# Will this change to a Trainium2 kernel pass its check?

The kernel runs 3 model parts in a row (persimmon, moonl, qwen317) on the 8 cores of one Trainium2 chip. It is written with Tile and Bass and kept as a source tree under src/, which a build step joins into one file. The check builds it, runs it in the instruction-level simulator with the race detector on, and compares the outputs with a reference. The source before the change passes.

## The change

~~~diff
--- a/src/ending.py
+++ b/src/ending.py
@@ -1,6 +1,5 @@
 from src.common.warm import keep
 from src.moonl import middle, mlp, tail
-from src.moonl import plan as moonl_plan
 from src.moonl.config import HIDDEN_BLOCKS, WIDTH
 from src.qwen317 import attend, enter, finish, prepare, project
 from src.qwen317 import plan as qwen317_plan
@@ -25,23 +24,22 @@
         for i, fill in enumerate(left):
             fill(m.banks[2 + i % 2])()
         keep(job, m.banks[7], 10)
-        arrived = gate_up.blocks(0, range(1))
+        gate_up.blocks(0, range(1))
         own = middle.flip(job, 1, normed, m.banks[4:6])
         middle.split_tokens(job, normed)
     x.gather(m.group1[:], own[:])
-    with job.section():
-        moonl_plan.load_down(job, [arrived])
-        qwen317_plan.load_weights(job, [arrived])
     with job.section():
         gate_up.blocks(0, range(1, 3))
         normed = middle.norm_rows(job, middle.sum_rows(job, 2, m.ring(4, 5, 6, 7)))
         gated = gate_up.blocks(0, range(3, HIDDEN_BLOCKS))
         job.result([m.group0], [gated])
-        gated = gate_up.blocks(1, range(HIDDEN_BLOCKS))
+        arrived = gate_up.blocks(1, range(1))
+        gated = gate_up.blocks(1, range(1, HIDDEN_BLOCKS))
         job.result([m.group1], [gated])
         own = middle.flip(job, 2, normed, m.banks[4:6])
         enter.selections(job)
         prepare.tables(job)
+        qwen317_plan.load_weights(job, [arrived])
     x.gather(m.group2[:], own[:])
     x.stack_rows(m.splits[:].rearrange("p j n -> p (j n)"), m.split_rows[16:32].rearrange("p j n -> p (j n)"))
     down(4, 0, 1)
--- a/src/handover.py
+++ b/src/handover.py
@@ -1,5 +1,6 @@
 from src.common.attend import advance
 from src.moonl import attention, enter, project
+from src.moonl import plan as moonl_plan
 from src.moonl.config import HALVES, ORDER, WIDTH, rows
 from src.persimmon import mlp, tail
 from src.qwen317 import plan as qwen317_plan
@@ -78,5 +79,7 @@
         qwen317_plan.load_output(job, [full])
     with job.tc.If(job.rank < 1):
         x.store(job.outs[0], pages, range(len(pages)))
+    with job.section():
+        moonl_plan.load_down(job)
     return units, steps
 
--- a/src/moonl/plan.py
+++ b/src/moonl/plan.py
@@ -28,7 +28,7 @@
     put("wlift", (128, 3, 512), BF16, 69120, (4, 7))
     put("wgu", (128, 12, 1024), BF16, 73728, (5, 9))
     put("wo2", (128, 2, 1536), BF16, 98304, (5, 8))
-    put("wdn2", (128, 4, 1536), BF16, 139264, (9, 10))
+    put("wdn2", (128, 4, 1536), BF16, 139264, (8, 10))
     put("qnT", (128, 2, 5, 128), BF16, 151552, (7, 8))
     put("knT", (128, 2, 5, 128), BF16, 154112, (7, 8))
     put("hid2T", (128, 4, 5, 128), BF16, 151552, (9, 10))
@@ -101,9 +101,9 @@
         for i in range(2):
             ks = slice(6 * i, 6 * i + 6)
             job.wgu_marks.append(load(m.wgu[:, ks, 512 * j : 512 * j + 512], w[:, ks, :], after))
-def load_down(job, after):
+def load_down(job):
     m = job.mem
     job.touch(m.wdn2)
     w = job.ins["moonl_w_down"].rearrange("(k p) c -> p k c", p=128)
-    job.wdn2_marks = [job.stream.load(m.wdn2[:, k : k + 2, :], w[:, k : k + 2, :], after) for k in (0, 2)]
+    job.wdn2_marks = [job.stream.load(m.wdn2[:, k : k + 2, :], w[:, k : k + 2, :]) for k in (0, 2)]
 
--- a/src/persimmon/opening.py
+++ b/src/persimmon/opening.py
@@ -2,7 +2,7 @@
 from src.common.stream import Batch
 from src.persimmon import norm_in, plan
 from src.persimmon.qkv import project
-from src.persimmon.rotate import Rotation, clear, spread_rows
+from src.persimmon.rotate import Rotation, clear, ones, spread_rows
 from src.persimmon.rotate import tables as turn_tables
 class Opening:
     def __init__(self, job):
@@ -23,6 +23,7 @@
         plan.load_own_rows(job, 0, batches[0])
         self.own = [[b.landed()] for b in batches]
         norms.constants(job)
+        ones(job)
         job.v_marks, job.qkT_marks = [None] * 6, [None] * 6
         clear(job)
         self.entry, self.rotation, self.sets, self.full = norm_in.Entry(job), Rotation(job), {}, {}
--- a/src/persimmon/plan.py
+++ b/src/persimmon/plan.py
@@ -42,7 +42,7 @@
     put("small_rows", (1, 896), BF16, 184256, (0, 0))
     put("norm_cols16", (128, 2, 16), BF16, 179968, (0, 0))
     put("norm_cols", (128, 2, 16), F32, 180032, (0, 0))
-    put("qkv_bias", (128, 768), BF16, 195072, (0.5, 0.5))
+    put("qkv_bias", (128, 768), BF16, 190976, (0.5, 0.5))
     put("room_b", (128, 32), F32, 180416, (0, 0))
     put("normed1", (48, 2048), BF16, 173056, (0, 0))
     put("table32", (128, 608), F32, 181248, (0, 0))
@@ -62,7 +62,7 @@
     put("rows0", (48, 2048), BF16, 196608, (0, 11))
     put("rows1", (48, 2048), BF16, 200704, (0, 11))
     for t in range(6):
-        put(f"page{t}", (128, 2048), BF16, 106496 + 4096 * t if t < 4 else 139264 + 4096 * (t - 4), (7, 8))
+        put(f"page{t}", (128, 2048), BF16, 106496 + 4096 * t if t < 4 else 139264 + 4096 * (t - 4), (7, 7))
     put("table16", (128, 608), BF16, 204800, (0, 11))
     put("vec_cols", (128, 128), F32, 212032, (0, 11))
     put("bias_rows", (33, 2048), BF16, 206432, (1, 7))
--- a/src/persimmon/rotate.py
+++ b/src/persimmon/rotate.py
@@ -5,11 +5,13 @@
 Op, Act = mybir.AluOpType, mybir.ActivationFunctionType
 AX = mybir.AxisListType
 PARTS = ((slice(0, TURN), slice(TURN, 2 * TURN), -1.0), (slice(TURN, 2 * TURN), slice(0, TURN), 1.0))
+def ones(job):
+    job.touch(job.mem.ones)
+    job.ones_ready = job.V.tick(job.dve.memset(job.mem.ones[:], 1.0))
 def spread_rows(job, landed, angles_landed, banks):
     m, pe = job.mem, job.pe
     job.touch(m.ones, m.small_rows, m.qkv_bias, m.head_gain, *(b.pair for b in banks))
-    job.ones_ready = job.V.tick(job.dve.memset(m.ones[:], 1.0))
-    hold(pe, job.ones_ready, landed)
+    hold(pe, job.ones_ready, landed, *(b.free for b in banks))
     pe.matmul(banks[0].f32, m.ones[:1, :], m.small_rows[:, :512], start=True, stop=True)
     full = job.P.tick(pe.matmul(banks[1].f32[:, :384], m.ones[:1, :], m.small_rows[:, 512:], start=True, stop=True))
     hold(job.dve, full)
--- a/src/qwen317/prepare.py
+++ b/src/qwen317/prepare.py
@@ -12,6 +12,7 @@
     full = job.P.tick(last)
     dst = m.kcache[:, 2 * pair : 2 * pair + 2, :].rearrange("p b k -> p (b k)")
     def copy():
+        job.touch(m.kcache, bank.pair)
         hold(job.act if pair % 2 else job.dve, full)
         if pair % 2:
             bank.free = job.A.tick(job.act.activation(dst, bank.b16, mybir.ActivationFunctionType.Copy))
~~~

## Review

The diff adds a call ones(job) in src/persimmon/opening.py after norms.constants(job), moves qkv_bias to 190976 and adds bank waits in spread_rows. This look at lines 1 to 75 of src/persimmon/opening.py asks where spread_rows is called, with which banks, and what stands between the early memset and it.

~~~text
$ cat -n src/persimmon/opening.py | sed -n '1,75p'
1	from src.common import norms, tables
2	from src.common.stream import Batch
3	from src.persimmon import norm_in, plan
4	from src.persimmon.qkv import project
5	from src.persimmon.rotate import Rotation, clear, spread_rows
6	from src.persimmon.rotate import tables as turn_tables
7	class Opening:
8	    def __init__(self, job):
9	        m = self.mem = job.mem
10	        self.job, job.x_marks, job.wqkv_marks = job, [], [[], []]
11	        batches = [Batch(job, engine, f"own_rows{half}") for half, engine in enumerate((job.sp, job.act))]
12	        columns, self.rows, self.angles = (Batch(job, job.sp, f"{n}_landed") for n in ("columns", "rows", "angles"))
13	        job.act.preload_act_table_set("natural_log_exp_and_others")
14	        plan.load_own_rows(job, 1, batches[1])
15	        plan.load_tile(job, 0)
16	        plan.load_norm_columns(job, columns)
17	        tables.load(job)
18	        plan.load_projections(job, 0)
19	        plan.load_tile(job, 1)
20	        plan.load_projections(job, 1)
21	        plan.load_tile(job, 2)
22	        plan.load_rows(job, self.rows, self.angles)
23	        plan.load_own_rows(job, 0, batches[0])
24	        self.own = [[b.landed()] for b in batches]
25	        norms.constants(job)
26	        job.v_marks, job.qkT_marks = [None] * 6, [None] * 6
27	        clear(job)
28	        self.entry, self.rotation, self.sets, self.full = norm_in.Entry(job), Rotation(job), {}, {}
29	        self.flipped = self.entry.flipped
30	        self.entry.warm(m.banks[7])
31	        self.entry.stats(0)
32	        self.entry.root(0)
33	        tables.cast(job)
34	        norm_in.columns(job, columns.landed())
35	        self.entry.norm(0)
36	        self.enter(0)
37	        measured = norm_in.measure_own(job, self.own[1])
38	        self.entry.stats(1)
39	        normed = norm_in.norm_own(job, measured)
40	        self.entry.root(1)
41	        self.entry.norm(1)
42	        self.part(0, range(0, 8))
43	        job.touch(m.firstT1)
44	        marks, _ = norm_in.flip(job, m.normed1, norm_in.ROWS, m.firstT1, normed, m.banks[4:6])
45	        job.result([m.firstT1], marks)
46	    def spread(self, vectors):
47	        tables.vectors(self.job, vectors)
48	        spread_rows(self.job, self.rows.landed(), self.angles.landed(), self.banks(2))
49	        turn_tables(self.job)
50	    def arrange(self):
51	        marks = norm_in.arrange(self.job)
52	        plan.load_weights(self.job, marks[-2:])
53	        self.flipped.update(dict.fromkeys(range(3, 6), marks))
54	    def banks(self, t):
55	        return (self.mem.banks[t], self.mem.banks[3 + t]) if t < 3 else (self.mem.banks[1], self.mem.banks[3])
56	    def part(self, t, blocks):
57	        self.full[t] = project(self.job, t, self.flipped[t], *self.banks(t), blocks)
58	    def quarter(self, t, i):
59	        self.part(t, range(4 * i, 4 * i + 4))
60	    def begin(self, t):
61	        self.sets[t] = self.rotation.begin(t, self.full[t], *self.banks(t))
62	    def measure(self, t):
63	        self.rotation.measure(self.sets[t])
64	    def finish(self, t):
65	        self.rotation.finish(self.sets[t])
66	    def flip(self, t, bank):
67	        self.rotation.flip(t, self.sets[t], self.mem.banks[bank])
68	    def enter(self, t):
69	        self.entry.flip(t, self.mem.banks[6:8])
70	    def projections(self, vectors):
71	        e = self.entry
72	        e.stats(2)
73	        self.part(0, range(8, 16))
74	        self.enter(1)
75	        self.spread(vectors)
~~~

Line 48 passes banks(2), which line 55 makes banks[2] and banks[5]; line 44 has norm_in.flip use banks[4:6] shortly before. The new qkv_bias address and the page lifetimes are set in src/persimmon/plan.py. Which tiles have bytes between 190976 and 192512, and with which phases?

~~~text
$ cat -n src/persimmon/plan.py | sed -n '1,80p'
1	import concourse.bass as bass
2	from src.common import attend
3	from src.common.arena import BF16, F32
4	EIGHT = ("core_a", "core_b", "hbm")
5	SHARDS = {
6	    **{f"persimmon_w_{n}": (None, EIGHT) for n in ("q", "k", "v", "up")},
7	    **{f"persimmon_b_{n}": (EIGHT,) for n in ("q", "k", "v", "up")},
8	    **{f"persimmon_w_{n}": (EIGHT, None) for n in ("o", "down")},
9	}
10	VECTORS = [f"persimmon_{n}" for n in ("g_m", "b_m", "b_up")]
11	def place(mem):
12	    put = mem.place
13	    for t in range(3):
14	        put(f"input{t}", (128, 2048), BF16, 4096 * t, (0, 0))
15	    put("first1", (128, 8, 16, 48), BF16, 12288, (0, 0))
16	    put("gathered0", (128, 8, 16, 32), BF16, 24576, (1, 4))
17	    put("gathered1", (128, 8, 16, 16), BF16, 32768, (1, 4))
18	    put("gathered2", (128, 8, 16, 48), BF16, 36864, (1, 4))
19	    put("hT", (128, 16, 768), BF16, 24576, (0, 0))
20	    for i in range(6):
21	        put(f"recv{i}", (128, 2048), BF16, 4096 * i, (1, 11))
22	    put("wqkv", (128, 3, 16, 256), BF16, 49152, (0, 0))
23	    put("wup", (128, 16, 1024), BF16, 73728, (0, 4))
24	    put("wdn0", (128, 2, 2048), BF16, 106496, (3, 6))
25	    put("wdn1", (128, 6, 2048), BF16, 114688, (0, 6))
26	    put("qz", (128, 4, 768), BF16, 106496, (0, 2))
27	    put("wo", (128, 2, 2048), BF16, 139264, (0, 2))
28	    put("kT", (128, 2, 768), BF16, 147456, (1, 2))
29	    put("v", (128, 6, 256), BF16, 153600, (0, 2))
30	    put("hidT", (128, 8, 6, 128), BF16, 139264, (3, 6))
31	    for i in range(2):
32	        put(f"qk{i}", (128, 8, 64), F32, 156672 + 2048 * i, (0, 0))
33	        put(f"turned{i}", (128, 8, 64), F32, 160768 + 2048 * i, (0, 0))
34	        put(f"squares{i}", (128, 8, 64), F32, 164864 + 2048 * i, (0, 0))
35	        put(f"crossed{i}", (128, 8, 32), F32, 168960 + 1024 * i, (0, 0))
36	        put(f"qkr{i}", (128, 512), BF16, 171008 + 1024 * i, (0, 0))
37	        put(f"qk_sums{i}", (128, 16), F32, 180288 + 64 * i, (0, 1))
38	    put("turn_a", (128, 6, 2, 64), F32, 206432, (0.5, 0.5))
39	    put("turn_b", (128, 6, 2, 32), F32, 193536, (0.5, 0.5))
40	    put("angles", (128, 2, 6, 16), BF16, 177792, (0, 0))
41	    put("head_gain", (128, 2, 64), F32, 183744, (0, 0))
42	    put("small_rows", (1, 896), BF16, 184256, (0, 0))
43	    put("norm_cols16", (128, 2, 16), BF16, 179968, (0, 0))
44	    put("norm_cols", (128, 2, 16), F32, 180032, (0, 0))
45	    put("qkv_bias", (128, 768), BF16, 195072, (0.5, 0.5))
46	    put("room_b", (128, 32), F32, 180416, (0, 0))
47	    put("normed1", (48, 2048), BF16, 173056, (0, 0))
48	    put("table32", (128, 608), F32, 181248, (0, 0))
49	    put("vec_rows", (128, 128), BF16, 186048, (0, 0))
50	    put("base0", (49, 2048), BF16, 49152, (1, 2))
51	    put("res0", (48, 2048), F32, 156672, (1, 5))
52	    put("res1", (48, 2048), F32, 164864, (1, 7))
53	    for i in range(2):
54	        put(f"relu{i}", (128, 384), F32, 151552 + 1536 * i, (3, 4))
55	    attend.place(mem, "p_", 173056, (1, 2))
56	    for i in range(3):
57	        put(f"send{i}", (128, 2048), BF16, 181248 + 4096 * i, (1, 10))
58	    put("firstT1", (128, 16, 48), BF16, 195072, (0, 0))
59	    put("flipped0", (128, 16, 32), BF16, 193536, (1, 4))
60	    put("flipped1", (128, 16, 16), BF16, 194560, (1, 4))
61	    put("flipped2", (128, 16, 48), BF16, 195072, (1, 4))
62	    put("rows0", (48, 2048), BF16, 196608, (0, 11))
63	    put("rows1", (48, 2048), BF16, 200704, (0, 11))
64	    for t in range(6):
65	        put(f"page{t}", (128, 2048), BF16, 106496 + 4096 * t if t < 4 else 139264 + 4096 * (t - 4), (7, 8))
66	    put("table16", (128, 608), BF16, 204800, (0, 11))
67	    put("vec_cols", (128, 128), F32, 212032, (0, 11))
68	    put("bias_rows", (33, 2048), BF16, 206432, (1, 7))
69	    put("ones", (33, 128), BF16, 211776, (0, 7))
70	    put("room", (128, 32), F32, 210528, (0, 11))
71	    put("room2", (128, 32), F32, 210656, (0, 11))
72	    put("eps", (128, 2), F32, 210784, (0, 11))
73	def load_tile(job, t):
74	    x = getattr(job.mem, f"input{t}")
75	    job.touch(x)
76	    job.x_marks.append(job.stream.load(x[:], job.ins["persimmon_x"][128 * t : 128 * t + 128, :]))
77	def load_norm_columns(job, batch):
78	    m, ins = job.mem, job.ins
79	    job.touch(m.norm_cols16)
80	    for j, n in enumerate(("g_a", "b_a")):
~~~

The hold in spread_rows now names b.free of both banks given by opening.py line 48, and the memset of ones is moved out of it. What are the engine order, the touches and the later users of qkv_bias in src/persimmon/rotate.py?

~~~text
$ cat -n src/persimmon/rotate.py | sed -n '1,70p'
1	from concourse import mybir
2	from src.common.norms import inverse_root
3	from src.common.order import Ring, hold
4	from src.persimmon.config import EPS, HEAD, SCALE, TILES, TURN
5	Op, Act = mybir.AluOpType, mybir.ActivationFunctionType
6	AX = mybir.AxisListType
7	PARTS = ((slice(0, TURN), slice(TURN, 2 * TURN), -1.0), (slice(TURN, 2 * TURN), slice(0, TURN), 1.0))
8	def spread_rows(job, landed, angles_landed, banks):
9	    m, pe = job.mem, job.pe
10	    job.touch(m.ones, m.small_rows, m.qkv_bias, m.head_gain, *(b.pair for b in banks))
11	    job.ones_ready = job.V.tick(job.dve.memset(m.ones[:], 1.0))
12	    hold(pe, job.ones_ready, landed)
13	    pe.matmul(banks[0].f32, m.ones[:1, :], m.small_rows[:, :512], start=True, stop=True)
14	    full = job.P.tick(pe.matmul(banks[1].f32[:, :384], m.ones[:1, :], m.small_rows[:, 512:], start=True, stop=True))
15	    hold(job.dve, full)
16	    banks[0].free = job.V.tick(job.dve.tensor_copy(m.qkv_bias[:, :512], banks[0].f32))
17	    hold(job.act, full)
18	    job.act.activation(m.qkv_bias[:, 512:], banks[1].f32[:, :256], Act.Copy)
19	    gains = m.head_gain[:].rearrange("p j e -> p (j e)")
20	    banks[1].free = job.A.tick(job.act.activation(gains, banks[1].f32[:, 256:384], Act.Copy))
21	    job.spread_marks = [banks[0].free, banks[1].free]
22	    job.angles_landed = angles_landed
23	def tables(job):
24	    m, pool, G = job.mem, job.pool, job.G
25	    job.touch(m.turn_a, m.turn_b, m.angles, m.head_gain)
26	    hold(pool, *job.spread_marks, job.angles_landed)
27	    cos, sin = m.angles[:, 0], m.angles[:, 1]
28	    for j, scale in ((0, SCALE), (1, 1.0)):
29	        every = lambda cut: m.head_gain[:, j, cut].unsqueeze(1).broadcast_to([128, TILES, cut.stop - cut.start])
30	        rest = slice(2 * TURN, HEAD)
31	        for to, other, sign in PARTS:
32	            pool.tensor_tensor(m.turn_a[:, :, j, to], cos, every(to), Op.mult)
33	            last = G.tick(pool.tensor_tensor(m.turn_b[:, :, j, to], sin, every(other), Op.mult))
34	            hold(pool, last)
35	            last = G.tick(pool.tensor_scalar(m.turn_b[:, :, j, to], m.turn_b[:, :, j, to], sign * scale, None, Op.mult))
36	        last = G.tick(pool.tensor_copy(m.turn_a[:, :, j, rest], every(rest)))
37	        if scale != 1.0:
38	            hold(pool, last)
39	            last = G.tick(pool.tensor_scalar(m.turn_a[:, :, j, :], m.turn_a[:, :, j, :], scale, None, Op.mult))
40	    job.turn_ready = last
41	def clear(job):
42	    m = job.mem
43	    job.touch(m.qz)
44	    for half in range(2):
45	        other = slice(64 - 64 * half, 128 - 64 * half)
46	        job.q_cleared = job.G.tick(job.pool.memset(m.qz[other, half::2, :], 0.0))
47	        hold(job.pool, job.q_cleared)
48	class Scratch:
49	    def __init__(self, m, i):
50	        self.qk, self.turned, self.squares = (getattr(m, f"{n}{i}") for n in ("qk", "turned", "squares"))
51	        self.crossed, self.qkr, self.sums = (getattr(m, f"{n}{i}") for n in ("crossed", "qkr", "qk_sums"))
52	        self.squared = self.reduced = self.summed = self.flipped = self.ready = None
53	class Rotation:
54	    def __init__(self, job):
55	        self.job, self.sets = job, Ring([Scratch(job.mem, i) for i in range(2)])
56	    def begin(self, t, full, qk_bank, v_bank):
57	        job, m, s = self.job, self.job.mem, self.sets.next()
58	        dve, act, pool = job.dve, job.act, job.pool
59	        job.touch(m.qkv_bias, m.v, m.turn_a, m.turn_b, qk_bank.pair, v_bank.pair)
60	        job.touch(s.qk, s.turned, s.squares, s.crossed)
61	        hold(dve, full, s.squared, s.summed, *job.spread_marks)
62	        flat = s.qk[:].rearrange("p h e -> p (h e)")
63	        qk = qk_bank.free = job.V.tick(dve.tensor_tensor(flat, qk_bank.f32, m.qkv_bias[:, :512], Op.add))
64	        hold(act, qk, s.reduced)
65	        s.squared = job.A.tick(act.activation(s.squares[:], s.qk[:], Act.Square))
66	        v_bank.free = job.V.tick(dve.tensor_tensor(m.v[:, t, :], v_bank.f32[:, :256], m.qkv_bias[:, 512:], Op.add))
67	        job.v_marks[t] = v_bank.free
68	        four = lambda ap: ap.rearrange("p (j h) e -> p j h e", j=2)
69	        spread = lambda ap: ap.unsqueeze(2).broadcast_to([128, 2, 4, ap.shape[-1]])
70	        hold(pool, qk, job.turn_ready, s.ready)
~~~

qkv_bias now covers 190976 to 192512 and send2 in plan.py line 57 starts at 189440, from phase 1; base and page tiles depend on phases too. Which tiles in other files of src/ are placed from 170000 up, or in the arena through other calls?

~~~text
$ grep -rnE '(put|mem\.place|place)\(.*(1[789][0-9]{4}|20[0-9]{4}|21[0-9]{4}|base|at|start|offset)' src
src/qwen317/plan.py:18:    put("gain3", (32, 2, 128), BF16, 206432, (8, 11))
src/qwen317/plan.py:19:    put("angles3", (32, 2, 64), BF16, 206944, (8, 11))
src/qwen317/plan.py:20:    put("turn3", (32, 2, 2, 128), F32, 207200, (8, 11))
src/qwen317/plan.py:21:    put("pick", (32, 242), F32, 209248, (8, 11))
src/qwen317/plan.py:25:    put("width_gain3", (128, 16), BF16, 210216 // 32 * 32 + 32, (8, 11))
src/qwen317/plan.py:28:    put("y3", (128, 256), BF16, 177152, (11, 11))
src/qwen317/plan.py:29:    put("y2", (128, 256), BF16, 177664, (11, 11))
src/qwen317/plan.py:37:    put("stats3", (32, 16), F32, 136704, (11, 11))
src/moonl/plan.py:22:    put("latent0", (128, 8, 4, 48), BF16, 39936, (5, 7))
src/moonl/plan.py:23:    put("latent1", (128, 8, 4, 32), BF16, 43008, (5, 7))
src/moonl/plan.py:37:    attend.place(mem, "m_", 173056, (8, 8))
src/moonl/plan.py:38:    put("own0", (128, 12, 48), BF16, 193536, (5, 7))
src/moonl/plan.py:39:    put("ownlat0", (128, 4, 48), BF16, 194688, (5, 7))
src/moonl/plan.py:40:    put("own1", (128, 12, 32), BF16, 195072, (5, 7))
src/moonl/plan.py:41:    put("ownlat1", (128, 4, 32), BF16, 195840, (5, 7))
src/moonl/plan.py:42:    put("owngroup0", (128, 12, 32), BF16, 193536, (8, 10))
src/moonl/plan.py:43:    put("owngroup1", (128, 12, 16), BF16, 194304, (8, 10))
src/moonl/plan.py:44:    put("owngroup2", (128, 12, 32), BF16, 194688, (8, 10))
src/moonl/plan.py:47:    put("lat32", (48, 128), F32, 104448, (5, 7))
src/moonl/plan.py:48:    put("latn", (48, 512), BF16, 104960, (5, 7))
src/moonl/plan.py:49:    put("room3", (128, 8), F32, 210816, (5, 11))
src/moonl/plan.py:50:    put("own_angles", (48, 2, 2, 32), BF16, 210848, (1, 7))
src/moonl/plan.py:51:    put("angles2", (128, 2, 5, 32), BF16, 211104, (1, 7))
src/moonl/plan.py:52:    put("odd_flag", (128, 1), F32, 211744, (0, 8))
src/moonl/plan.py:54:    put("wide_angles", (128, 2, 5, 128), BF16, 176896, (5, 7))
src/moonl/plan.py:55:    put("latp", (128, 3, 5, 128), BF16, 173056, (7, 7))
src/moonl/plan.py:60:        put(f"yrows{name}", (rows, 1536), BF16, at, (10, 11))
src/moonl/plan.py:61:    put("split_rows", (32, 2, 1536), BF16, 173056, (9, 9))
src/common/arena.py:19:    def place(self, name, shape, dtype, at, phases):
src/common/attend.py:7:def place(mem, prefix, at, phases):
src/common/attend.py:9:        mem.place(f"{prefix}probs{i}", (128, 768), BF16, at + 1536 * i, phases)
src/common/attend.py:10:        mem.place(f"{prefix}probsT{i}", (128, 768), BF16, at + 3072 + 1536 * i, phases)
src/common/attend.py:11:        mem.place(f"{prefix}mixT{i}", (128, 256), BF16, at + 6144 + 512 * i, phases)
src/common/attend.py:12:    mem.place(f"{prefix}soft_room", (128, 8), F32, at + 7168, phases)
src/common/attend.py:64:            yield self.output(self.late_banks)
src/persimmon/plan.py:16:    put("gathered0", (128, 8, 16, 32), BF16, 24576, (1, 4))
src/persimmon/plan.py:17:    put("gathered1", (128, 8, 16, 16), BF16, 32768, (1, 4))
src/persimmon/plan.py:18:    put("gathered2", (128, 8, 16, 48), BF16, 36864, (1, 4))
src/persimmon/plan.py:36:        put(f"qkr{i}", (128, 512), BF16, 171008 + 1024 * i, (0, 0))
src/persimmon/plan.py:37:        put(f"qk_sums{i}", (128, 16), F32, 180288 + 64 * i, (0, 1))
(68 lines in all)
~~~

Tiles are placed with an offset and a pair of phases, through mem.place, defined in src/common/arena.py, from which the types are imported. How does src/common/arena.py treat offset and phase pair, and what becomes of page phases (7, 7)?

~~~text
$ cat -n src/common/arena.py | sed -n '1,80p'
1	from concourse import mybir
2	from src.common.order import Ring
3	F32, BF16 = mybir.dt.float32, mybir.dt.bfloat16
4	SIZE = {F32: 4, BF16: 2}
5	BASE = 16512
6	BYTES = 212736
7	class Bank:
8	    def __init__(self, pair, half):
9	        self.pair = pair
10	        self.f32 = pair[:, 512 * half : 512 * half + 512]
11	        self.b16 = self.f32.bitcast(BF16)
12	        self.free = None
13	class Arena:
14	    def __init__(self, nc):
15	        self.nc, self.placed, self.mem = nc, [], {}
16	        self.slab = nc.alloc_sbuf_tensor("slab", [128, BYTES], mybir.dt.uint8)
17	        self.pairs = [nc.alloc_psum_tensor(f"pair{i}", [128, 1024], F32) for i in range(4)]
18	        self.banks = [Bank(self.pairs[i // 2], i % 2) for i in range(8)]
19	    def place(self, name, shape, dtype, at, phases):
20	        size = SIZE[dtype]
21	        for n in shape[1:]:
22	            size *= n
23	        assert at % 32 == 0 and at + size <= BYTES, (name, at, size)
24	        for other, lo, hi, first, last in self.placed:
25	            apart = at >= hi or lo >= at + size or phases[0] > last or first > phases[1]
26	            assert apart, f"{name} at {at}+{size} meets {other} at {lo}..{hi}"
27	        self.placed.append((name, at, at + size, *phases))
28	        self.mem[name] = self.nc.alloc_sbuf_tensor_at(name, list(shape), dtype, offset=BASE + at)
29	        return self.mem[name]
30	    def __getattr__(self, name):
31	        return self.__dict__["mem"][name]
32	    def numbered(self, name, numbers):
33	        return [self.mem[f"{name}{i}"] for i in numbers]
34	    def ring(self, *numbers):
35	        return Ring(self.banks[i] for i in numbers)
~~~

Arena.place asserts apart placements by phase with inclusive ends, so page (7, 7) and wdn2 (8, 10) are separable by the check itself. Open hazards: bank 5 overwritten before the reader from norm_in.flip (opening.py line 44), since ones_ready was a late vector tick; qkv_bias over older users; wdn2 over live pages; job.touch of ones. What readers and free marks does src/persimmon/norm_in.py set?

~~~text
$ cat -n src/persimmon/norm_in.py | sed -n '1,80p'
1	from concourse import mybir
2	from src.common.flip import flip_rows
3	from src.common.norms import layer_stats, part_stats
4	from src.common.order import Ring, Slot, hold
5	from src.persimmon.config import BLOCKS, EPS
6	Op, Act = mybir.AluOpType, mybir.ActivationFunctionType
7	ROWS = 48
8	ON_ACT = (2, 5, 8, 11, 14)
9	def columns(job, landed):
10	    m = job.mem
11	    job.touch(m.norm_cols16, m.norm_cols)
12	    hold(job.dve, landed)
13	    job.norm_cols_ready = job.V.tick(job.dve.tensor_copy(m.norm_cols[:], m.norm_cols16[:]))
14	def measure_own(job, arrived):
15	    m, x = job.mem, job.mem.rows1
16	    job.touch(x, m.room)
17	    hold(job.dve, *arrived)
18	    last = part_stats(job, [(i, x[:, 512 * i : 512 * i + 512]) for i in range(4)], m.room[:ROWS, :])
19	    return layer_stats(job, last, EPS, m.room[:ROWS, :])
20	def norm_own(job, measured):
21	    m, (mean, scale, ready) = job.mem, measured
22	    job.touch(m.rows1, m.normed1, m.room)
23	    hold(job.dve, ready)
24	    return job.V.tick(job.dve.tensor_scalar(m.normed1[:], m.rows1[:], mean, scale, Op.subtract, Op.mult))
25	def flip(job, src, rows, out, normed, banks, each=None):
26	    m = job.mem
27	    job.touch(src, m.norm_cols)
28	    hold(job.dve, job.norm_cols_ready)
29	    hold(job.act, job.norm_cols_ready)
30	    block = lambda k: src[:].rearrange("p (c k) -> p k c", k=BLOCKS)[:, k, :]
31	    gain, bias = (lambda k: m.norm_cols[:, 0, k : k + 1]), (lambda k: m.norm_cols[:, 1, k : k + 1])
32	    return flip_rows(job, block, rows, BLOCKS, banks, out, gain, bias, (normed, job.tables_ready), each=each)
33	class Entry:
34	    def __init__(self, job):
35	        m = job.mem
36	        self.job, self.rooms, self.tile, self.flipped = job, Ring([Slot(m.room2), Slot(m.room_b)]), {}, {}
37	    def warm(self, bank):
38	        job, x = self.job, self.job.mem.input0
39	        job.touch(x, bank.pair)
40	        hold(job.pe, job.x_marks[0])
41	        for _ in range(8):
42	            last = job.pe.matmul(bank.f32, x[:, :128], x[:, :512], start=True, stop=True)
43	        self.warmed = job.P.tick(last)
44	    def stats(self, t):
45	        job, room, x = self.job, self.rooms.next(), getattr(self.job.mem, f"input{t}")
46	        job.touch(room.t, x)
47	        hold(job.dve, job.x_marks[t], room.free)
48	        self.tile[t] = x, room, part_stats(job, [(i, x[:, 512 * i : 512 * i + 512]) for i in range(4)], room.t[:])
49	    def root(self, t):
50	        x, room, last = self.tile[t]
51	        self.job.touch(room.t)
52	        self.tile[t] = x, room, layer_stats(self.job, last, EPS, room.t[:])
53	    def norm(self, t):
54	        job, act, dve = self.job, self.job.act, self.job.dve
55	        x, room, (mean, scale, ready) = self.tile[t]
56	        job.touch(x, room.t)
57	        hold(dve, ready, self.warmed)
58	        if t == 2:
59	            shifted = job.V.tick(dve.tensor_scalar(room.t[:, 28:29], mean, scale, -1.0, Op.mult, Op.mult))
60	            hold(act, shifted)
61	            room.free = job.A.tick(act.activation(x[:], x[:], Act.Identity, bias=room.t[:, 28:29], scale=scale))
62	        else:
63	            room.free = job.V.tick(dve.tensor_scalar(x[:], x[:], mean, scale, Op.subtract, Op.mult))
64	    def flip(self, t, banks):
65	        job, (x, room, _) = self.job, self.tile[t]
66	        job.touch(job.mem.hT)
67	        out = job.mem.hT[:, :, 128 * t : 128 * t + 128]
68	        self.flipped[t] = []
69	        flip(job, x, 128, out, room.free, banks, self.flipped[t])
70	def arrange(job):
71	    m, marks = job.mem, []
72	    src = m.first1
73	    job.touch(m.hT)
74	    for k in range(BLOCKS):
75	        dst = m.hT[:, k, 384:].rearrange("p (t r i) -> p r t i", t=3, r=8)
76	        part = src[:, :, k, :].rearrange("p r (t i) -> p r t i", i=16)
77	        if k in ON_ACT:
78	            marks.append(job.A.tick(job.act.activation(dst, part, Act.Copy)))
79	        else:
80	            marks.append(job.V.tick(job.dve.tensor_copy(dst, part)))
~~~

The moves of ones, qkv_bias and load_down rest on what touch, hold and flip do, all named in the diff or in opening.py and norm_in. Where in src/ are touch, hold and result defined, and which lines use ones, ones_ready, load_down, wdn2 marks, load_weights, pages and the flip function?

~~~text
$ grep -rnE 'def (touch|hold|result|flip|section|load|wait|tick)\b|ones_ready|m\.ones|load_down|wdn2|"page|\.flip\(job|qwen317_plan\.load_weights|norms\.constants' src
src/ending.py:29:        own = middle.flip(job, 1, normed, m.banks[4:6])
src/ending.py:33:        moonl_plan.load_down(job, [arrived])
src/ending.py:34:        qwen317_plan.load_weights(job, [arrived])
src/ending.py:42:        own = middle.flip(job, 2, normed, m.banks[4:6])
src/ending.py:56:        enter.flip(job, copies, flip_bank)
src/handover.py:29:        own, flipped = enter.flip(job, 0, m.entry_normed, normed, "moonl_g_a", m.banks[4:6])
src/handover.py:45:        own, flipped = enter.flip(job, 1, m.entry_normed, normed, "moonl_g_a", m.banks[4:6])
src/qwen317/enter.py:38:def flip(job, copies, bank):
src/moonl/mlp.py:38:    job.touch(m.hid2T, m.wdn2)
src/moonl/mlp.py:40:    weights = lambda k, cut: m.wdn2[:, k, cut]
src/moonl/mlp.py:41:    return partial_sums(job, banks, rows, HIDDEN_BLOCKS, weights, range(WIDTH // 512), out, (wait, *job.wdn2_marks))
src/moonl/plan.py:31:    put("wdn2", (128, 4, 1536), BF16, 139264, (9, 10))
src/moonl/plan.py:104:def load_down(job, after):
src/moonl/plan.py:106:    job.touch(m.wdn2)
src/moonl/plan.py:108:    job.wdn2_marks = [job.stream.load(m.wdn2[:, k : k + 2, :], w[:, k : k + 2, :], after) for k in (0, 2)]
src/moonl/enter.py:32:def flip(job, half, normed, ready, gain, banks):
src/moonl/middle.py:35:def flip(job, group, normed, banks):
src/moonl/program.py:18:        own = middle.flip(job, 0, middle.norm_rows(job, summed), m.banks[4:6])
src/schedule.py:14:    buffers += m.numbered("recv", range(6)) + m.numbered("page", range(6)) + m.numbered("leaf", range(5))
src/schedule.py:17:        persimmon_plan.load_down_rest(job, [mark])
src/common/stream.py:6:    def load(self, dst, src, after=()):
src/common/stream.py:17:    def load(self, dst, src):
src/common/tables.py:10:def load(job):
src/common/order.py:8:    def tick(self, inst):
src/common/order.py:14:def hold(engine, *marks):
src/common/job.py:24:    def section(self):
src/common/job.py:35:    def touch(self, *tensors):
src/common/job.py:40:    def result(self, tensors, marks):
src/common/attend.py:90:    def flip(self, u):
src/persimmon/norm_in.py:25:def flip(job, src, rows, out, normed, banks, each=None):
src/persimmon/norm_in.py:64:    def flip(self, t, banks):
src/persimmon/tail.py:8:    job.touch(res, m.ones, m.bias_rows)
src/persimmon/tail.py:9:    hold(job.pe, job.bias_row_marks[1], job.ones_ready)
src/persimmon/tail.py:10:    bias = m.ones[32:33, :], m.bias_rows[32:33, :]
src/persimmon/tail.py:17:    return [(getattr(m, f"page{t}"), getattr(m, f"rows{t // 3}")[16 * (t % 3) : 16 * (t % 3) + 16, :]) for t in range(TILES)]
src/persimmon/opening.py:25:        norms.constants(job)
src/persimmon/opening.py:44:        marks, _ = norm_in.flip(job, m.normed1, norm_in.ROWS, m.firstT1, normed, m.banks[4:6])
src/persimmon/opening.py:66:    def flip(self, t, bank):
src/persimmon/plan.py:65:        put(f"page{t}", (128, 2048), BF16, 106496 + 4096 * t if t < 4 else 139264 + 4096 * (t - 4), (7, 8))
src/persimmon/plan.py:106:def load_down_rest(job, after):
(54 lines in all)
~~~

norm_in.flip passes banks[4:6] to flip_rows, imported in norm_in.py line 2 from src/common/flip.py, with norm_cols waits; it does not itself set a free mark. Does flip_rows store bank.free for the reader of bank 5, and on which engine?

~~~text
$ cat -n src/common/flip.py | sed -n '1,40p'
1	from concourse import mybir
2	from src.common.order import hold
3	Op, Act = mybir.AluOpType, mybir.ActivationFunctionType
4	def flip_rows(job, block, rows, blocks, banks, out, gain, bias=None, wait=(), keep=slice(None), each=None):
5	    pe, half, marks = job.pe, (blocks + 1) // 2, []
6	    runs = lambda ap: ap.rearrange("p (j i) -> p j i", i=16)
7	    job.touch(job.mem.table16)
8	    hold(pe, *wait)
9	    for which, bank in enumerate(banks):
10	        ks = range(half) if which == 0 else range(half, blocks)
11	        job.touch(bank.pair)
12	        hold(pe, bank.free)
13	        for at, k in enumerate(ks):
14	            last = pe.transpose(bank.b16[:, rows * at : rows * at + rows], block(k), job.ident[:rows, :rows])
15	        full = job.P.tick(last)
16	        hold(job.dve if which else job.act, full)
17	        for at, k in enumerate(ks):
18	            piece, dst = runs(bank.b16[:, rows * at : rows * at + rows])[:, keep], runs(out[:, k, :])
19	            if which == 0:
20	                last = job.act.activation(dst, piece, Act.Identity, bias=bias(k) if bias else 0.0, scale=gain(k))
21	            elif bias:
22	                last = job.dve.tensor_scalar(dst, piece, gain(k), bias(k), Op.mult, Op.add)
23	            else:
24	                last = job.dve.tensor_scalar(dst, piece, gain(k), None, Op.mult)
25	            if each is not None or at == len(ks) - 1:
26	                bank.free = (job.V if which else job.A).tick(last)
27	            if each is not None:
28	                each.append(bank.free)
29	        marks.append(bank.free)
30	    return marks, full
~~~

Yes: lines 25 to 26 tick bank 5 on vector after its last reader and store it in bank.free, so the new hold covers that drain. src/common/job.py line 24 defines section and line 35 touch. What do they order between tiles at the same bytes, such as page4 and wdn2, and for ones touched early?

~~~text
$ cat -n src/common/job.py | sed -n '1,75p'
1	from contextlib import contextmanager
2	from src.common.arena import Arena
3	from src.common.exchange import Exchange
4	from src.common.order import Clock, hold
5	from src.common.stream import Stream
6	class Job:
7	    def __init__(self, tc, ins, outs):
8	        self.tc, self.nc, self.ins, self.outs = tc, tc.nc, ins, outs
9	        nc = tc.nc
10	        self.pe, self.dve, self.act, self.pool, self.sp = nc.tensor, nc.vector, nc.scalar, nc.gpsimd, nc.sync
11	        self.P, self.V, self.A, self.G = (Clock(tc, f"{n}_count") for n in ("pe", "dve", "act", "pool"))
12	        self.mem = Arena(nc)
13	        self.early, self.late = tc.alloc_semaphore("section_open"), tc.alloc_semaphore("section_result")
14	        self.stream = Stream(self, depth=12)
15	        self.exchange = Exchange(self)
16	        self.rank_on_act, self._rank = self.act.partition_id(), None
17	        self.done, self.results, self.sends = None, [], 0
18	    @property
19	    def rank(self):
20	        if self._rank is None:
21	            self._rank = self.sp.partition_id()
22	        return self._rank
23	    @contextmanager
24	    def section(self):
25	        self.done, self.results = {(self.early, 1): [], (self.late, 1): []}, []
26	        with self.tc.tile_critical(done=self.done):
27	            self.pe.nop().then_inc(self.early, 1)
28	            yield
29	            hold(self.pool, *self.results)
30	            self.pool.nop().then_inc(self.late, 1)
31	        self.done = None
32	    def send_rows(self):
33	        self.sends = self.sends % 3 + 1
34	        return getattr(self.mem, f"send{self.sends - 1}")
35	    def touch(self, *tensors):
36	        listed = self.done[self.early, 1]
37	        for t in tensors:
38	            if all(t.name != x.name for x in listed):
39	                listed.append(t[:])
40	    def result(self, tensors, marks):
41	        self.done[self.late, 1] += [t[:] for t in tensors]
42	        self.results += marks
~~~

A touched tensor is listed under the early mark, which pe.nop raises at section open, and results under the late one; touch gives no order inside a section, so a load that follows a use in its own section has to get its order from a mark. That leaves the ending hazard open: Qwen weights now load in the big section after group 1's first block. How do the surrounding lines of src/ending.py order gate_up, gathers, flips and down?

~~~text
$ cat -n src/ending.py | sed -n '1,64p'
1	from src.common.warm import keep
2	from src.moonl import middle, mlp, tail
3	from src.moonl import plan as moonl_plan
4	from src.moonl.config import HIDDEN_BLOCKS, WIDTH
5	from src.qwen317 import attend, enter, finish, prepare, project
6	from src.qwen317 import plan as qwen317_plan
7	def fillers(job):
8	    job.key_marks = [None] * 8
9	    return [lambda bank, pair=pair: prepare.flip_keys(job, pair, bank) for pair in range(8)]
10	def run(job, attended, left):
11	    m, x = job.mem, job.exchange
12	    banks, sum_banks, flip_bank = m.ring(0, 1, 2, 3), m.ring(6, 7), m.banks[4]
13	    gate_up = mlp.GateUp(job)
14	    def down(*tiles):
15	        for t in tiles:
16	            out = job.send_rows()
17	            with job.section():
18	                copies, _ = mlp.down(job, t, out, banks, gate_up.ready)
19	                job.result([out], copies)
20	            if t == 4:
21	                x.stack_rows(m.recv5[:, :WIDTH], out[112:128, :WIDTH])
22	            x.scatter(getattr(m, f"recv{t}")[:, :WIDTH], out[:, :WIDTH])
23	    with job.section():
24	        normed = middle.norm_rows(job, middle.sum_rows(job, 1, sum_banks))
25	        for i, fill in enumerate(left):
26	            fill(m.banks[2 + i % 2])()
27	        keep(job, m.banks[7], 10)
28	        arrived = gate_up.blocks(0, range(1))
29	        own = middle.flip(job, 1, normed, m.banks[4:6])
30	        middle.split_tokens(job, normed)
31	    x.gather(m.group1[:], own[:])
32	    with job.section():
33	        moonl_plan.load_down(job, [arrived])
34	        qwen317_plan.load_weights(job, [arrived])
35	    with job.section():
36	        gate_up.blocks(0, range(1, 3))
37	        normed = middle.norm_rows(job, middle.sum_rows(job, 2, m.ring(4, 5, 6, 7)))
38	        gated = gate_up.blocks(0, range(3, HIDDEN_BLOCKS))
39	        job.result([m.group0], [gated])
40	        gated = gate_up.blocks(1, range(HIDDEN_BLOCKS))
41	        job.result([m.group1], [gated])
42	        own = middle.flip(job, 2, normed, m.banks[4:6])
43	        enter.selections(job)
44	        prepare.tables(job)
45	    x.gather(m.group2[:], own[:])
46	    x.stack_rows(m.splits[:].rearrange("p j n -> p (j n)"), m.split_rows[16:32].rearrange("p j n -> p (j n)"))
47	    down(4, 0, 1)
48	    with job.section():
49	        gated = gate_up.blocks(2, range(HIDDEN_BLOCKS))
50	        job.result([m.group2], [gated])
51	        copies = enter.pick(job, m.recv5, m.splits, banks)
52	        qwen317_plan.load_values(job, [gated])
53	    down(2)
54	    with job.section():
55	        prepare.clear(job, [attended])
56	        enter.flip(job, copies, flip_bank)
57	        job.act.preload_act_table_set("natural_log_exp_and_others")
58	        enter.measure(job, copies)
59	        read = project.project(job, m.banks[5])
60	    down(3)
61	    with job.section():
62	        finish.clear(job, [read])
63	        scored = attend.scores(job, m.banks[6], flip_bank)
64	        softened = attend.soften(job, m.banks[6], scored)
~~~

The diff moves qwen317_plan.load_weights and gives it the mark of blocks(1, range(1)) where it had the mark of blocks(0, range(1)). Which tiles does load_weights in src/qwen317/plan.py write, at what bytes, with which phases, and does any of its tiles lie inside 139264 to 151552 in phase 8?

~~~text
$ cat -n src/qwen317/plan.py | sed -n '1,80p'
1	import numpy as np
2	from src.common.arena import BF16, F32
3	EIGHT = ("core_a", "core_b", "hbm")
4	SHARDS = {
5	    **{f"qwen317_w_{n}": (None, EIGHT) for n in "qkv"},
6	    **{f"qwen317_{n}_past": (None, EIGHT, None, None) for n in "kv"},
7	    "qwen317_w_o": (EIGHT, None),
8	}
9	def place(mem):
10	    put = mem.place
11	    put("kcache", (128, 16, 512), BF16, 49152, (8, 11))
12	    put("wqkv3", (128, 16, 512), BF16, 106496, (9, 10))
13	    put("wo3", (128, 2, 2048), BF16, 65536, (8, 11))
14	    put("spread_o", (128, 2, 8, 128), BF16, 106496, (11, 11))
15	    put("vcache", (128, 16, 4, 128), BF16, 73728, (10, 11))
16	    put("spread_q", (128, 16, 32), BF16, 98304, (10, 11))
17	    put("spread_p", (128, 4, 16, 32), BF16, 99328, (10, 11))
18	    put("gain3", (32, 2, 128), BF16, 206432, (8, 11))
19	    put("angles3", (32, 2, 64), BF16, 206944, (8, 11))
20	    put("turn3", (32, 2, 2, 128), F32, 207200, (8, 11))
21	    put("pick", (32, 242), F32, 209248, (8, 11))
22	    put("place3", (32, 240), BF16, 138624, (9, 11))
23	    put("twice3", (128, 2, 32), BF16, 139104, (9, 11))
24	    put("x3", (32, 2048), BF16, 122880, (10, 11))
25	    put("width_gain3", (128, 16), BF16, 210216 // 32 * 32 + 32, (8, 11))
26	    put("partials3", (128, 8, 1, 256), BF16, 33792, (11, 11))
27	    put("squares3", (32, 2048), BF16, 126976, (11, 11))
28	    put("y3", (128, 256), BF16, 177152, (11, 11))
29	    put("y2", (128, 256), BF16, 177664, (11, 11))
30	    put("h3T", (128, 16, 32), BF16, 131072, (11, 11))
31	    put("qk3", (32, 2, 128), F32, 132096, (11, 11))
32	    put("v3", (32, 128), F32, 133120, (11, 11))
33	    put("turned3", (32, 2, 128), F32, 133632, (11, 11))
34	    put("crossed3", (32, 2, 128), F32, 134656, (11, 11))
35	    put("junk3", (32, 128), F32, 135680, (11, 11))
36	    put("qkr3", (32, 2, 128), BF16, 136192, (11, 11))
37	    put("stats3", (32, 16), F32, 136704, (11, 11))
38	    put("p3", (32, 512), BF16, 136768, (11, 11))
39	    put("mix3", (32, 128), F32, 137792, (11, 11))
40	    put("mixr3", (32, 128), BF16, 138304, (11, 11))
41	def load_keys(job, after):
42	    m = job.mem
43	    job.touch(m.kcache)
44	    src = job.ins["qwen317_k_past"].rearrange("b o (p j) e -> p (b o) (j e)", j=4)
45	    job.kcache_marks = [job.stream.load(m.kcache[:, 4 * i : 4 * i + 4, :], src[:, 4 * i : 4 * i + 4], after) for i in range(4)]
46	def load_values(job, after):
47	    m = job.mem
48	    job.touch(m.vcache)
49	    src = job.ins["qwen317_v_past"].rearrange("b o (p j) e -> p (b o) j e", j=4)
50	    job.vcache_marks = [job.stream.load(m.vcache[:, 4 * i : 4 * i + 4], src[:, 4 * i : 4 * i + 4], after) for i in range(4)]
51	def load_weights(job, after):
52	    m, load = job.mem, job.stream.load
53	    job.touch(m.wqkv3)
54	    job.wqkv3_marks = []
55	    for n, at, width in (("q", 0, 256), ("k", 256, 128), ("v", 384, 128)):
56	        w = job.ins[f"qwen317_w_{n}"].rearrange("(p k) c -> p k c", k=16)
57	        job.wqkv3_marks.append(load(m.wqkv3[:, :, at : at + width], w, after))
58	def load_output(job, after):
59	    job.touch(job.mem.wo3)
60	    wo = job.ins["qwen317_w_o"].rearrange("(k p) c -> p k c", p=128)
61	    job.wo3_mark = job.stream.load(job.mem.wo3[:], wo, after)
62	def load_small(job, after):
63	    m, ins, load = job.mem, job.ins, job.stream.load
64	    job.touch(m.gain3, m.angles3, m.pick, m.width_gain3)
65	    job.small3_marks = [load(m.width_gain3[:], ins["qwen317_g_a"].rearrange("(p k) -> p k", k=16), after)]
66	    for j, n in enumerate(("g_qn", "g_kn")):
67	        g = ins[f"qwen317_{n}"].rearrange("(o c) -> o c", o=1).broadcast_to([32, 128])
68	        job.small3_marks.append(load(m.gain3[:, j, :], g, after))
69	    for j, n in enumerate(("cos", "sin")):
70	        job.small3_marks.append(load(m.angles3[:, j, :], ins[f"qwen317_{n}"].broadcast_to([32, 64]), after))
71	    table, rows = np.zeros((32, 242), np.float32), np.arange(32)
72	    table[rows, rows % 2] = 1.0
73	    table[rows, 2 + 112 + rows // 2] = 0.5
74	    pick = job.nc.inline_tensor(table, name="pick")
75	    job.small3_marks.append(load(m.pick[:], pick[:, :], after))
~~~

The diff widens wdn2 to phases (8, 10) and drops its after mark, and Arena.place refuses placements that meet both in bytes and in phases. Which moonl tiles of src/moonl/plan.py lie inside 139264 to 151552 in phase 8, and which tiles lie where the Qwen weights land?

~~~text
$ cat -n src/moonl/plan.py | sed -n '8,87p'
8	    "moonl_w_lift": (None, FOUR),
9	    "moonl_w_o": (FOUR, None),
10	    "moonl_w_gate": (None, EIGHT),
11	    "moonl_w_up": (None, EIGHT),
12	    "moonl_w_down": (EIGHT, None),
13	}
14	VECTORS = [f"moonl_{n}" for n in ("g_a", "g_c", "g_m")]
15	def place(mem):
16	    put = mem.place
17	    put("tokens0", (128, 8, 12, 48), BF16, 24576, (5, 7))
18	    put("tokens1", (128, 8, 12, 32), BF16, 33792, (5, 7))
19	    put("group0", (128, 8, 12, 32), BF16, 24576, (8, 9))
20	    put("group1", (128, 8, 12, 16), BF16, 30720, (8, 9))
21	    put("group2", (128, 8, 12, 32), BF16, 33792, (8, 9))
22	    put("latent0", (128, 8, 4, 48), BF16, 39936, (5, 7))
23	    put("latent1", (128, 8, 4, 32), BF16, 43008, (5, 7))
24	    put("v2", (128, 5, 256), BF16, 45056, (7, 8))
25	    put("krT", (128, 5, 128), BF16, 47616, (7, 8))
26	    put("wq2", (128, 12, 384), BF16, 49152, (4, 7))
27	    put("wkv", (128, 12, 448), BF16, 58368, (4, 7))
28	    put("wlift", (128, 3, 512), BF16, 69120, (4, 7))
29	    put("wgu", (128, 12, 1024), BF16, 73728, (5, 9))
30	    put("wo2", (128, 2, 1536), BF16, 98304, (5, 8))
31	    put("wdn2", (128, 4, 1536), BF16, 139264, (9, 10))
32	    put("qnT", (128, 2, 5, 128), BF16, 151552, (7, 8))
33	    put("knT", (128, 2, 5, 128), BF16, 154112, (7, 8))
34	    put("hid2T", (128, 4, 5, 128), BF16, 151552, (9, 10))
35	    put("res20", (48, 1536), F32, 156672, (8, 11))
36	    put("res21", (32, 1536), F32, 164864, (8, 11))
37	    attend.place(mem, "m_", 173056, (8, 8))
38	    put("own0", (128, 12, 48), BF16, 193536, (5, 7))
39	    put("ownlat0", (128, 4, 48), BF16, 194688, (5, 7))
40	    put("own1", (128, 12, 32), BF16, 195072, (5, 7))
41	    put("ownlat1", (128, 4, 32), BF16, 195840, (5, 7))
42	    put("owngroup0", (128, 12, 32), BF16, 193536, (8, 10))
43	    put("owngroup1", (128, 12, 16), BF16, 194304, (8, 10))
44	    put("owngroup2", (128, 12, 32), BF16, 194688, (8, 10))
45	    put("entry_normed", (48, 1536), BF16, 156672, (6, 7))
46	    put("middle_normed", (48, 1536), BF16, 130048, (8, 9))
47	    put("lat32", (48, 128), F32, 104448, (5, 7))
48	    put("latn", (48, 512), BF16, 104960, (5, 7))
49	    put("room3", (128, 8), F32, 210816, (5, 11))
50	    put("own_angles", (48, 2, 2, 32), BF16, 210848, (1, 7))
51	    put("angles2", (128, 2, 5, 32), BF16, 211104, (1, 7))
52	    put("odd_flag", (128, 1), F32, 211744, (0, 8))
53	    put("qrz", (128, 2, 5, 128), BF16, 122880, (7, 8))
54	    put("wide_angles", (128, 2, 5, 128), BF16, 176896, (5, 7))
55	    put("latp", (128, 3, 5, 128), BF16, 173056, (7, 7))
56	    put("qt", (128, 384), F32, 135424, (7, 7))
57	    put("qx", (128, 384), F32, 136960, (7, 7))
58	    put("qraw", (128, 384), BF16, 138496, (7, 7))
59	    for name, rows, at in (("00", 32, 103424), ("11", 32, 46080), ("21", 16, 173056), ("20", 48, 178176)):
60	        put(f"yrows{name}", (rows, 1536), BF16, at, (10, 11))
61	    put("split_rows", (32, 2, 1536), BF16, 173056, (9, 9))
62	    put("splits", (128, 2, 1536), BF16, 39936, (9, 11))
63	    for t in range(5):
64	        put(f"leaf{t}", (128, 1536), BF16, {0: 24576, 1: 27648, 4: 30720, 2: 139264, 3: 142336}[t], (10, 11) if t in (0, 1, 4) else (11, 11))
65	    for i in range(2):
66	        put(f"turn2_{i}", (128, 5, 128), F32, 125440 + 2560 * i, (7, 7))
67	        put(f"silu{i}", (128, 384), F32, 162816 + 8192 * i, (9, 10))
68	def load_projections(job, after):
69	    m, ins, load = job.mem, job.ins, job.stream.load
70	    job.touch(m.wq2, m.wkv, m.wlift, m.angles2, m.own_angles, m.odd_flag)
71	    odd = job.rank % 2
72	    by_block = lambda name: ins[f"moonl_{name}"].rearrange("(k p) c -> p k c", p=128)
73	    job.wkv_mark = load(m.wkv[:], by_block("w_kv"), after)
74	    job.wq2_marks = []
75	    for h in range(2):
76	        for first, width, at in ((0, 128, 128 * h), (128, 64, 256 + 64 * h)):
77	            src = by_block("w_q")[:, :, bass.ds(odd * 192 + (192 * h + first), width)]
78	            job.wq2_marks.append(load(m.wq2[:, :, at : at + width], src, after))
79	    job.wlift_mark = load(m.wlift[:], by_block("w_lift")[:, :, bass.ds(odd * 256, 512)], after)
80	    job.angle2_marks = []
81	    for j, n in enumerate(("cos", "sin")):
82	        src = ins[f"moonl_{n}"]
83	        job.angle2_marks.append(load(m.angles2[:, j], src.rearrange("(t p) c -> p t c", p=128)))
84	        for t in range(5):
85	            half, at = t // 3, 16 * (t % 3)
86	            own = src[bass.ds(job.rank * 16 + 128 * t, 16), :]
87	            job.angle2_marks.append(load(m.own_angles[at : at + 16, half, j, :], own))
~~~

The lines read show page tiles 0 to 5 as the only phase 7 placements in these files that meet the bytes of wqkv3 or wdn2, and phase 8 free there once pages end at 7. They did not show src/handover.py, src/common/stream.py or src/common/exchange.py. The question now is whether the changed kernel passes the check.

## Verdict

1. The change moves the ones memset earlier, moves qkv_bias, and loads wdn2 and wqkv3 at other points.
2. Banks: ones_ready was a vector tick after norm_in.flip, so it covered bank 5's vector drain. spread_rows gets banks 2 and 5 (opening.py 48, 55). flip.py 25-26 stores the last vector reader of bank 5 in bank.free, and the new hold waits for it. Closed for bank 5; earlier uses of bank 2 were not traced.
3. qkv_bias takes 190976 to 192512. In the plan lines read, send2 (189440, phases 1 to 10) meets it and nothing of phase 0 does. res0 and base0, placed over qk0 and wqkv from phase 1, make it likely that sends come after the rotations. The order itself was not read, so this is open but weighed low.
4. wdn2 takes 139264 to 151552. Pages 4 and 5 lie there, now to phase 7, so the assertion at arena.py 24-26 finds no phase overlap. touch lists wdn2 at section open, which likely waits for the page stores in handover.py; that file was not read.
5. wqkv3 takes 106496 to 122880, clear of middle_normed (130048) and wgu (73728 to 98304). arrived comes from gate_up in the same section and needs group1, gathered before it at line 31. No cycle is seen.
6. The stream slots were not read. This weighs most and likely comes out as ordered waits. The kernel likely passes.

Forecast: passes.

## The check

~~~text
tile_stack_persimmon_moonl_qwen317.py: 43 modules, 2246 lines
Relative error of output 0 in the simulator: 3.856e-03
Relative error of output 1 in the simulator: 5.331e-03
Relative error of output 2 in the simulator: 5.058e-03
1 passed
~~~

## What the pass rests on

The check passed, which leaves open why. Without b.free the matmul into bank 5 would need another wait between the flip's vector drain and spread_rows; opening.py line 47 calls tables.vectors just before. Does src/common/tables.py make the tensor engine wait on a vector tick later than that drain?

~~~text
$ cat -n src/common/tables.py | sed -n '1,60p'
1	import numpy as np
2	from src.common.arena import BF16, F32
3	from src.common.order import hold
4	from src.common.stream import Batch
5	P = 128
6	OUT_OF_SIGHT = -1e30
7	SEL = 80
8	SWAP = 2 * P + 2 * SEL + 16
9	OWN = SWAP + P
10	def load(job):
11	    table = np.zeros((P, OWN + 48), np.float32)
12	    table[:, :P] = np.eye(P)
13	    table[:, P : 2 * P] = np.where(np.arange(P)[:, None] >= np.arange(P)[None, :], 0.0, OUT_OF_SIGHT)
14	    table[np.arange(P), 2 * P + SEL + np.arange(P) % 16] = 1.0
15	    table[np.arange(P), SWAP + (np.arange(P) ^ 32)] = 1.0
16	    table[:48, OWN:], table[48, OWN:] = np.eye(48), 1.0
17	    source = job.nc.inline_tensor(table, name="tables")
18	    batch = Batch(job, job.sp, "tables_landed")
19	    batch.load(job.mem.table32[:], source[:, :])
20	    job.table_landed = batch.landed()
21	def cast(job):
22	    m = job.mem
23	    job.touch(m.table32, m.table16)
24	    hold(job.dve, job.table_landed)
25	    job.tables_ready = job.V.tick(job.dve.tensor_copy(m.table16[:], m.table32[:]))
26	    job.ident = m.table16[:, :P]
27	    job.causal = m.table16[:, P : 2 * P]
28	def adder(job, tile, rows):
29	    start = 2 * P + SEL - 16 * tile
30	    return job.mem.table16[:, start : start + rows]
31	def own(job, rows):
32	    return job.mem.table16[:49, OWN : OWN + rows]
33	def swap(job):
34	    return job.mem.table16[:, SWAP : SWAP + P]
35	def vectors(job, names):
36	    m, at, first = job.mem, 0, {}
37	    job.touch(m.vec_rows)
38	    batch = Batch(job, job.sp, "vectors_landed")
39	    for name in names:
40	        src = job.ins[name]
41	        n = src.shape[0] // P
42	        batch.load(m.vec_rows[at : at + n, :], src.rearrange("(n p) -> n p", p=P))
43	        first[name], at = at, at + n
44	    job.vec_first, job.vec_count, job.vec_landed = first, at, batch.landed()
45	def columns(job, bank):
46	    m, n = job.mem, job.vec_count
47	    job.touch(m.vec_rows, m.vec_cols, bank.pair)
48	    hold(job.pe, job.tables_ready, job.vec_landed, bank.free)
49	    flipped = job.P.tick(job.pe.transpose(bank.b16[:, :n], m.vec_rows[:n, :], job.ident[:n, :n]))
50	    hold(job.dve, flipped)
51	    bank.free = job.cols_ready = job.V.tick(job.dve.tensor_copy(m.vec_cols[:, :n], bank.b16[:, :n]))
52	def column(job, name, k):
53	    at = job.vec_first[name] + k
54	    return job.mem.vec_cols[:, at : at + 1]
~~~

The function hold, imported in rotate.py line 3 from src/common/order.py, takes bank marks that may still be None, and Clock gives the ticks. How does src/common/order.py skip None?

~~~text
$ cat -n src/common/order.py | sed -n '1,50p'
1	from typing import NamedTuple
2	class Mark(NamedTuple):
3	    sem: object
4	    n: int
5	class Clock:
6	    def __init__(self, tc, name):
7	        self.sem, self.n = tc.alloc_semaphore(name), 0
8	    def tick(self, inst):
9	        inst.then_inc(self.sem, 1)
10	        self.n += 1
11	        return Mark(self.sem, self.n)
12	    def last(self):
13	        return Mark(self.sem, self.n)
14	def hold(engine, *marks):
15	    for m in marks:
16	        if m is not None:
17	            engine.wait_ge(m.sem, m.n)
18	class Ring:
19	    def __init__(self, items):
20	        self.items, self.k = list(items), 0
21	    def next(self):
22	        self.k += 1
23	        return self.items[(self.k - 1) % len(self.items)]
24	class Slot:
25	    def __init__(self, t):
26	        self.t, self.free = t, None
~~~

opening.py lines 70 to 75 show projections run after __init__, with part(0, range(8, 16)) and enter(1) on the tensor engine first. Which holds on pe stand in src/?

~~~text
$ grep -rnE 'projections\(|Opening\(|hold\(pe|hold\(job\.pe|\.spread\(|def project' src
src/qwen317/project.py:6:def project(job, bank):
src/qwen317/project.py:9:    hold(pe, job.h3_ready, bank.free, *job.wqkv3_marks)
src/qwen317/enter.py:17:    hold(pe, job.turn3_ready)
src/qwen317/enter.py:21:        hold(pe, bank.free)
src/qwen317/enter.py:41:    hold(pe, bank.free, *copies)
src/qwen317/finish.py:21:    hold(pe, mixed, job.wo3_mark, bank.free)
src/qwen317/finish.py:33:    hold(pe, bank.free, job.turn3_ready)
src/qwen317/prepare.py:8:    hold(pe, bank.free, job.kcache_marks[pair // 2])
src/qwen317/attend.py:14:    hold(pe, job.qk3_ready, flip_bank.free)
src/qwen317/attend.py:22:    hold(pe, flip_bank.free, bank.free, *job.key_marks)
src/qwen317/attend.py:45:    hold(pe, softened, flip_bank.free)
src/qwen317/attend.py:56:    hold(pe, flip_bank.free, bank.free, *job.vcache_marks)
src/qwen317/attend.py:67:    hold(pe, ready, flip_bank.free)
src/qwen317/attend.py:70:    flip_bank.free = V.tick(finish.spread(job, flip_bank.b16[:, :ROWS]))
src/moonl/mlp.py:16:        hold(pe, *job.wgu_marks)
src/moonl/mlp.py:21:                hold(pe, bank.free)
src/moonl/project.py:19:        hold(pe, job.widened, bank.free)
src/moonl/project.py:41:        hold(pe, bank.free)
src/moonl/project.py:56:        hold(pe, *job.wq2_marks)
src/moonl/project.py:70:        hold(pe, copied, swapped.free)
src/moonl/project.py:103:        hold(pe, job.wlift_mark, *self.moved)
src/moonl/project.py:115:            hold(pe, bank.free)
src/moonl/plan.py:68:def load_projections(job, after):
src/moonl/enter.py:44:    hold(pe, *flipped, job.wkv_mark, bank.free)
src/moonl/enter.py:67:    hold(pe, ready, flip_bank.free)
src/schedule.py:18:        moonl_plan.load_projections(job, [mark])
src/common/flip.py:8:    hold(pe, *wait)
src/common/flip.py:12:        hold(pe, bank.free)
src/common/products.py:6:    hold(pe, *wait)
src/common/products.py:10:        hold(pe, bank.free)
src/common/warm.py:5:        hold(job.pe, job.tables_ready, bank.free)
src/common/tables.py:48:    hold(job.pe, job.tables_ready, job.vec_landed, bank.free)
src/common/fold.py:11:        hold(pe, bank.free)
src/common/attend.py:70:        hold(pe, *(b.free for b in u.banks), *self.view.score_marks(u.tile))
src/common/attend.py:98:        hold(pe, ready, u.bank.free)
src/common/attend.py:109:        hold(pe, u.bank.free, *view.value_marks(u.tile))
src/common/attend.py:111:            hold(pe, self.mix_bank.free)
src/common/attend.py:128:        hold(pe, mixed, bank.free, *view.out_marks)
src/persimmon/norm_in.py:40:        hold(job.pe, job.x_marks[0])
src/persimmon/tail.py:9:    hold(job.pe, job.bias_row_marks[1], job.ones_ready)
(57 lines in all)
~~~

tables.vectors (lines 35 to 44) adds no tensor wait, and hold skips None marks, so that route does not cover bank 5's drain. The grep did show src/schedule.py, a sequencing file. Does it put a section boundary between the opening's flip and projections?

~~~text
$ cat -n src/schedule.py | sed -n '1,60p'
1	from src import ending, handover
2	from src.moonl import plan as moonl_plan
3	from src.moonl import program as moonl_program
4	from src.persimmon import plan as persimmon_plan
5	from src.persimmon import program as persimmon_program
6	from src.qwen317 import plan as qwen317_plan
7	VECTORS = persimmon_plan.VECTORS + moonl_plan.VECTORS
8	def run(job):
9	    persimmon_plan.place(job.mem)
10	    moonl_plan.place(job.mem)
11	    qwen317_plan.place(job.mem)
12	    m = job.mem
13	    buffers = [m.gathered0, m.gathered1, m.gathered2, m.tokens0, m.tokens1, m.latent0, m.latent1, m.partials3]
14	    buffers += m.numbered("recv", range(6)) + m.numbered("page", range(6)) + m.numbered("leaf", range(5))
15	    buffers += m.numbered("group", range(3)) + [m.splits]
16	    def begun(mark):
17	        persimmon_plan.load_down_rest(job, [mark])
18	        moonl_plan.load_projections(job, [mark])
19	    def raised(mark):
20	        moonl_plan.load_gate_up(job, [mark])
21	        moonl_plan.load_attention(job, [mark])
22	    with job.tc.manual_schedule():
23	        opened = persimmon_program.opening(job, VECTORS)
24	        with job.exchange.block([t[:] for t in buffers], sends=39):
25	            persimmon_program.attention_and_up(job, *opened, begun, raised)
26	            units, steps = handover.down_and_entry(job)
27	            units.fillers = ending.fillers(job)
28	            moonl_program.attention_and_middle(job, steps)
29	            ending.run(job, units.read, units.fillers)
~~~

Those lines show opening called before the exchange block, but no section boundary between flip and projections, so that question stays open. The patch drops the bank waits in spread_rows alone. Does the check then report the unordered access to bank 5?

The hold on b.free in spread_rows guards PSUM bank 5. norm_in.flip (opening.py 44) drains it on the vector engine, and flip.py line 26 stores that tick as bank.free. The moved ones memset ticks before the drain, so ones_ready no longer covers it. tables.vectors adds no tensor wait, and norm_in.flip of tile 1 waits for room.free, a tick older than the drain. Without the hold the bias matmul into bank 5 should be unordered with the vector reads of the transposed rows, and the race detector should report it.

~~~diff
--- a/src/persimmon/rotate.py
+++ b/src/persimmon/rotate.py
@@ -11,7 +11,7 @@
 def spread_rows(job, landed, angles_landed, banks):
     m, pe = job.mem, job.pe
     job.touch(m.ones, m.small_rows, m.qkv_bias, m.head_gain, *(b.pair for b in banks))
-    hold(pe, job.ones_ready, landed, *(b.free for b in banks))
+    hold(pe, job.ones_ready, landed)
     pe.matmul(banks[0].f32, m.ones[:1, :], m.small_rows[:, :512], start=True, stop=True)
     full = job.P.tick(pe.matmul(banks[1].f32[:, :384], m.ones[:1, :], m.small_rows[:, 512:], start=True, stop=True))
     hold(job.dve, full)
~~~

A data race: the race detector should stop with a RaceCondition on pair2, between the tensor engine's matmul in spread_rows and the vector engine's read of bank 5 in flip_rows.

~~~text
tile_stack_persimmon_moonl_qwen317.py: 43 modules, 2246 lines
E   concourse.bass_interp.WorkerRaceCondition: Worker process crashed during simulation: 1 (exit code 1), 2 (exit code 1), 3 (exit code 1), 4 (exit code 1), 5 (exit code 1), 6 (exit code 1), 7 (exit code 1), 8 (exit code 1)
E   Worker 1 raised bass_rust.PsumBankConflict: PSUM bank conflict (core 0): PE WRITE(pair2) and the earlier DVE READ(pair2) both use PSUM bank 5, partitions 0-31, and nothing orders them: the earlier instruction is DVE instruction #39 and engine PE is only synchronized with DVE instructions through #31. Two engines may not access one 2048-byte PSUM bank within the same 32-partition quadrant at the same time, reads included and whether or not their bytes overlap (here partitions 0-127 on DVE and 0-127 on PE): the bank is one single-ported RAM per partition and the hardware does not arbitrate. On trn2 the NEFF runs to completion and NRT reports TRAINIUM_NC_ERROR_TYPE_PSUM_COLLISION (NRT_EXEC_COMPLETED_WITH_ERR, code 1004), a colliding read can return corrupted data and a colliding Activation or DVE write is mostly dropped; measured for every pairing of a PE write, an Activation read or write and a DVE read or write in one block, clean across quadrants and across banks. Order the two with a semaphore wait, or put them on different banks. (neuron-cc's scheduler fences such pairs, in a p
E   Prior Instruction I-472 : DVE TensorScalarPtr out=[dt.bfloat16@timed_kernel/firstT1_158_set+720:[[768, 128], [1, 48]]] in=[dt.bfloat16@pair2_set+1360:[[2048, 128], [1, 48]], dt.float32@timed_kernel/norm_cols_137_set+15:[[32, 128], [1, 1]], dt.float32@timed_kernel/norm_cols_137_set+31:[[32, 128], [1, 1]]] op0=AluOpType.mult reverse0=False op1=AluOpType.add reverse1=False apply_transpose=False is_tensor_scalar_addr=False is_scalar_tensor_tensor=False is_tensor_tensor_scan=False negate_second_output=False  update:S[dve_count]++1 layer=timed_kernel
E   Current Instruction I-565 :  PE Matmult out=[dt.float32@pair2_set+512:[[1024, 128], [1, 384]]] in=[dt.bfloat16@timed_kernel/small_rows_135_set+512:[[896, 1], [1, 384]], dt.bfloat16@timed_kernel/ones_173_set:[[128, 1], [1, 128]]] start_tensor_calc=True stop_tensor_calc=True tile_size=(32, 128) tile_position=(0, 0)  update:S[pe_count]++1 layer=timed_kernel
E   Prior READ AP: PhysicalAccessPattern(ap=[[2048, 128], [1, 48]], offset=1360, dtype=dt.bfloat16, dynamic_ap_info=None, memref='pair2', memsetref='pair2_set', shape_register=None, bass_ap=None)
E   Current WRITE AP: PhysicalAccessPattern(ap=[[1024, 128], [1, 384]], offset=512, dtype=dt.float32, dynamic_ap_info=None, memref='pair2', memsetref='pair2_set', shape_register=None, bass_ap=None)
E   Prior Instruction Traceback:
E     File "test_sim_stack_persimmon_moonl_qwen317.py", line 1161, in test_tile_stack_persimmon_moonl_qwen317
E       _rtest()
E     File "test_sim_stack_persimmon_moonl_qwen317.py", line 867, in test_tile_stack_persimmon_moonl_qwen317
E       _ret = tile_stack_persimmon_moonl_qwen317_kernel(tc, ins, outs)
E     File "src/main.py:9, in tile_stack_persimmon_moonl_qwen317_kernel
E       schedule__run(common_job__Job(tc, ins, outs))
E     File "src/schedule.py:23, in schedule__run
E       opened = persimmon_program__opening(job, schedule__VECTORS)
E     File "src/persimmon/program.py:15, in persimmon_program__opening
E       first = persimmon_opening__Opening(job)
E     File "src/persimmon/opening.py:45, in __init__
E       marks, _ = persimmon_norm_in__flip(job, m.normed1, persimmon_norm_in__ROWS, m.firstT1, normed, m.banks[4:6])
E     File "src/persimmon/norm_in.py:32, in persimmon_norm_in__flip
E       return common_flip__flip_rows(job, block, rows, persimmon_config__BLOCKS, banks, out, gain, bias, (normed, job.tables_ready), each=each)
E     File "src/common/flip.py:22, in common_flip__flip_rows
E       last = job.dve.tensor_scalar(dst, piece, gain(k), bias(k), common_flip__Op.mult, common_flip__Op.add)
E   Current Instruction Traceback:
E     File "test_sim_stack_persimmon_moonl_qwen317.py", line 1161, in test_tile_stack_persimmon_moonl_qwen317
E       _rtest()
E     File "test_sim_stack_persimmon_moonl_qwen317.py", line 867, in test_tile_stack_persimmon_moonl_qwen317
E       _ret = tile_stack_persimmon_moonl_qwen317_kernel(tc, ins, outs)
E     File "src/main.py:9, in tile_stack_persimmon_moonl_qwen317_kernel
E       schedule__run(common_job__Job(tc, ins, outs))
E     File "src/schedule.py:23, in schedule__run
E       opened = persimmon_program__opening(job, schedule__VECTORS)
E     File "src/persimmon/program.py:18, in persimmon_program__opening
E       first.projections(vectors)
E     File "src/persimmon/opening.py:76, in projections
E       self.spread(vectors)
E     File "src/persimmon/opening.py:49, in spread
E       persimmon_rotate__spread_rows(self.job, self.rows.landed(), self.angles.landed(), self.banks(2))
E     File "src/persimmon/rotate.py:16, in persimmon_rotate__spread_rows
E       full = job.P.tick(pe.matmul(banks[1].f32[:, :384], m.ones[:1, :], m.small_rows[:, 512:], start=True, stop=True))
E   (The other workers' errors are in this exception's `raised`, and on stderr.)
1 failed
~~~

## Why

In src/persimmon/rotate.py, spread_rows writes PSUM bank 5 (pair2), which the flip at src/persimmon/opening.py line 44 drains on the vector engine. The moved memset of ones ticks before that drain, so ones_ready does not cover it; bank.free, set at src/common/flip.py line 26, does. With the free marks of both banks dropped, the check failed with a PsumBankConflict on bank 5: PE was synchronized with DVE only through #31, and the read was #39. The runs do not isolate bank 2's mark, or the moves of qkv_bias and of the wdn2 and wqkv3 loads.

The bias matmul into bank 5 held where the tensor engine waited for a vector tick no earlier than the flip's last read, and failed where its latest vector wait lay before that read.

Read before the verdict: src/persimmon/opening.py:1-75, src/persimmon/plan.py:1-80, src/persimmon/rotate.py:1-70, src/common/arena.py:1-80, src/persimmon/norm_in.py:1-80, src/common/flip.py:1-40, src/common/job.py:1-75, src/ending.py:1-64, src/qwen317/plan.py:1-80, src/moonl/plan.py:8-87.
